# Will this change to a Trainium2 kernel pass its check?

The kernel runs 3 model parts in a row (qwen306, citri, f5) on the 8 cores of one Trainium2 chip. It is written with Tile and Bass and kept as a source tree under src/, which a build step joins into one file. The check builds it, runs it in the instruction-level simulator with the race detector on, and compares the outputs with a reference. The source before the change passes.

## The change

~~~diff
--- a/src/f5/mlp.py
+++ b/src/f5/mlp.py
@@ -7,15 +7,16 @@
 ALU, ACT = mybir.AluOpType, mybir.ActivationFunctionType
 HALVES = slice(0, 4), slice(4, 8)
 DOWN, TURN = (2, 3, 4, 5), (0, 1, 6, 7)
-def mlp(k):
-    f, c = k.f, k.consts
-    with Section(k, "f5_mlp") as s:
+def front(k):
+    with Section(k, "f5_up") as s:
         x16 = project(k, s)
         h, sq, xb = centre(k, s, x16)
-        gelu = up(k, s, h, sq)
-        s.dve.need(xb)
-        down(k, s, gelu)
-        s.ends_at(x16[-1], f["x16"])
+        up(k, s, h, sq)
+        s.ends_at(xb, k.f["xb"], k.f["mod"])
+        s.ends_at(x16[-1], k.f["x16"])
+def back(k):
+    with Section(k, "f5_down") as s:
+        down(k, s)
 def gate(f, chunk, i):
     return f["mod"][:, 8 * chunk + i : 8 * chunk + i + 1]
 def project(k, s):
@@ -103,26 +104,26 @@
             s.dve.need(m, biased[g])
             m = s.dve(nc.vector.tensor_tensor(out=pre, in0=pre, in1=f["bup"][:, four].unsqueeze(2).to_broadcast([128, 4, 64]), op=ALU.add))
             s.act.need(m)
-            out = nc.scalar.activation(f["hid"][:, four, :], pre, ACT.Gelu_apprx_tanh)
+            out = nc.scalar.activation(f[f"hid{g}"][:], pre, ACT.Gelu_apprx_tanh)
         else:
             s.act.need(m, biased[g])
             for i in range(4):
-                out = nc.scalar.activation(f["hid"][:, 4 * g + i, :], pre[:, i, :], ACT.Gelu_apprx_tanh, bias=f["bup"][:, 4 * g + i : 4 * g + i + 1])
+                out = nc.scalar.activation(f[f"hid{g}"][:, i, :], pre[:, i, :], ACT.Gelu_apprx_tanh, bias=f["bup"][:, 4 * g + i : 4 * g + i + 1])
         gelu.append(s.act(out))
+        s.ends_at(gelu[g], f[f"hid{g}"], ar.psum[2 + g // 2])
     for g in range(4):
         k.stream.free(s, f"fup{g}", done[g])
     s.ends_at(done[3], f["h2"], f["sq"])
     s.ends_at(m, f["rsS"], c.cols[2])
     s.ends_at(gelu[3], f["nrm"], f["bup"])
-    return gelu
-def down(k, s, gelu):
+def down(k, s):
     nc, f, c, ar = k.nc, k.f, k.consts, k.arena
     downs = [k.stream.use(s, f"fdown{j}") for j in range(4)]
     y, n = [], KT // PARTS
     def product(i, k0=0, k1=HT):
         for kk in range(k0, k1, 4):
-            s.pe.need(gelu[kk // 4], downs[kk // 4][1])
-        pairs = [(cols(blocks(downs[kk // 4][0].t, 4)[:, kk % 4, :], i), f["hid"][:, kk, :]) for kk in range(k0, k1)]
+            s.pe.need(downs[kk // 4][1])
+        pairs = [(cols(blocks(downs[kk // 4][0].t, 4)[:, kk % 4, :], i), f[f"hid{kk // 4}"][:, kk % 4, :]) for kk in range(k0, k1)]
         return chain(s, cols(ar.bank(DOWN[i // n]), i % n, 64), pairs, first=not k0, more=k1 < HT)
     def turn(part):
         s.pe.need(y[part])
@@ -135,7 +136,6 @@
         product(n * part, 0, 4)
     for k0, parts in ((4, range(3)), (0, (3,)), (4, (3,)), (8, range(4))):
         for part in parts:
-            s.pe.need(gelu[1])
             product(n * part, k0, k0 + 4)
     for part in range(PARTS):
         product(n * part, 12)
@@ -152,5 +152,5 @@
     for j in range(4):
         k.stream.free(s, f"fdown{j}", last)
     s.ends_at(y[-1], f["xb"], f["mod"], f["y2T"], ar.psum[1], ar.psum[2], c.ident)
-    s.ends_at(last, f["hid"])
+    s.ends_at(last, *(f[f"hid{g}"] for g in range(4)))
 
--- a/src/f5/plan.py
+++ b/src/f5/plan.py
@@ -44,7 +44,7 @@
     "x2": (17408, [P, 8, 64], F32),
     "h2": (61440, [P, 8, 66], BF16),
     "bup": (60928, [P, 16], F32),
-    "hid": (67840, [P, 16, 64], BF16),
+    **{f"hid{g}": (67840 + 512 * g, [P, 4, 64], BF16) for g in range(4)},
     "y2T": (69888, [P, 8, 64], BF16),
     "x16": (71168, [P, 8, 64], BF16),
     **{f"y2all{i}": (36864 + 16 * WIDE * i, [64, 8, WIDE], BF16) for i in range(SENDS)},
--- a/src/schedule.py
+++ b/src/schedule.py
@@ -83,10 +83,11 @@
         f5_attention.attention(k)
         late.finish(k)
         x.to_each(f["mR"][:], *((to, f[f"mix{to // 2}"][64 * (to % 2) : 64 * (to % 2) + 64, :]) for to in range(8)), sent=2, ahead=[(y1, 3)], behind=[(y0, 4)])
+        f5_mlp.front(k)
     moves = [[(f[f"y2all{i}"][:], f[f"y2all{i}"][:, 0])] for i in range(SENDS)]
     outs = others(*moves)
     with exchange(k, *outs, stream="out", sems=SENDS) as x:
-        f5_mlp.mlp(k)
+        f5_mlp.back(k)
         qwen_output.store(k, "A")
         citri_output.store(k)
         qwen_output.store(k, "B")
~~~

## Review

The diff splits mlp into front and back, drops mlp's explicit need on xb and down's explicit needs on gelu, and puts ends_at in their place. What do project, centre and up in src/f5/mlp.py return and record, and which engines write xb, x16 and the tiles that the second section reads?

~~~text
$ cat -n src/f5/mlp.py | sed -n '1,80p'
1	from concourse import mybir
2	from src.common.mm import blocks, chain, cols, turn_blocks
3	from src.common.norm import mean_over_width, rstd_diagonal, spread
4	from src.common.order import Section
5	from src.common.warm import warm
6	from src.f5.config import EPS, GATE_A, GATE_M, HT, KT, PARTS, SENDS, SHIFT_M, WARM, WIDE
7	ALU, ACT = mybir.AluOpType, mybir.ActivationFunctionType
8	HALVES = slice(0, 4), slice(4, 8)
9	DOWN, TURN = (2, 3, 4, 5), (0, 1, 6, 7)
10	def mlp(k):
11	    f, c = k.f, k.consts
12	    with Section(k, "f5_mlp") as s:
13	        x16 = project(k, s)
14	        h, sq, xb = centre(k, s, x16)
15	        gelu = up(k, s, h, sq)
16	        s.dve.need(xb)
17	        down(k, s, gelu)
18	        s.ends_at(x16[-1], f["x16"])
19	def gate(f, chunk, i):
20	    return f["mod"][:, 8 * chunk + i : 8 * chunk + i + 1]
21	def project(k, s):
22	    nc, f, ar = k.nc, k.f, k.arena
23	    wo = [k.stream.use(s, f"fwo{j}") for j in range(2)]
24	    nc.scalar.preload_act_table(ACT.Gelu_apprx_tanh)
25	    s.dve(nc.vector.tensor_copy(f["h2"][:, :, 64:65], f["mod"][:, 8 * SHIFT_M : 8 * SHIFT_M + 8].unsqueeze(2)))
26	    warm(k, s, WARM["mix"], 5)
27	    mix = []
28	    for who, copy, half, bank in ((s.act, nc.scalar.copy, HALVES[0], 4), (s.dve, nc.vector.tensor_copy, HALVES[1], 7)):
29	        wide = ar.bank16(bank)[:, 0:256]
30	        turned = s.pe(turn_blocks(s, wide, [f["mR"][:, r, :] for r in range(half.start, half.stop)]))
31	        who.need(turned)
32	        mix += [who(copy(f["mA"][:, half, :], wide.rearrange("p (r t) -> p r t", t=64)))] * 4
33	    s.ends_at(turned, f["mR"])
34	    s.pe.need(*[x for _, x in wo])
35	    x16 = []
36	    for g in range(4):
37	        bank, pair = ar.bank(g), range(2 * g, 2 * g + 2)
38	        for i in pair:
39	            m = chain(s, cols(bank, i % 2, 64), [(cols(blocks(wo[r // 4][0].t, 4)[:, r % 4, :], i), f["mA"][:, r, :]) for r in range(KT)], mix)
40	            if i == 0:
41	                s.sp.need(s.pe(m))
42	        last = s.pe(m)
43	        s.dve.need(last)
44	        for i in pair:
45	            x2 = s.dve(nc.vector.scalar_tensor_tensor(out=f["x2"][:, i, :], in0=cols(bank, i % 2, 64), scalar=gate(f, GATE_A, i), in1=f["xb"][:, i, :], op0=ALU.mult, op1=ALU.add))
46	        s.act.need(x2)
47	        x16.append(s.act(nc.scalar.copy(f["x16"][:, pair[0] : pair[1] + 1, :], f["x2"][:, pair[0] : pair[1] + 1, :])))
48	    for j in range(2):
49	        k.stream.free(s, f"fwo{j}", last)
50	    s.ends_at(last, f["mA"])
51	    return x16
52	def centre(k, s, x16):
53	    nc, f = k.nc, k.f
54	    acc = k.arena.bank(0)[:, 0:64]
55	    mean = mean_over_width(k, s, acc, [f["x16"][:, i, :] for i in range(KT)], x16)
56	    warm(k, s, WARM["square"], 5)
57	    s.dve.need(mean)
58	    wide = lambda ap: ap.unsqueeze(2).to_broadcast([128, 4, 64])
59	    h, sq = [], []
60	    for a in HALVES:
61	        m = s.dve(nc.vector.scalar_tensor_tensor(out=f["cen"][:, a, :], in0=acc.unsqueeze(1).to_broadcast([128, 4, 64]), scalar=-1.0, in1=f["x2"][:, a, :], op0=ALU.mult, op1=ALU.add))
62	        s.act.need(m)
63	        sq.append(s.act(nc.scalar.activation(f["sq"][:, a, :], f["cen"][:, a, :], ACT.Square)))
64	        s.dve.need(m)
65	        h.append(s.dve(nc.vector.tensor_tensor(out=f["h2"][:, a, 0:64], in0=f["cen"][:, a, :], in1=wide(f["mod1"][:, 8:16][:, a]), op=ALU.mult)))
66	    xb = s.dve(nc.vector.tensor_tensor(out=f["xb"][:], in0=f["x2"][:], in1=f["mb"][:, 8:16].unsqueeze(2).to_broadcast([128, KT, 64]), op=ALU.add))
67	    s.ends_at(h[1], f["mod1"])
68	    s.ends_at(sq[1], f["cen"])
69	    s.ends_at(xb, f["x2"], f["mb"])
70	    return h, sq, xb
71	def up(k, s, h, sq):
72	    nc, f, c, ar = k.nc, k.f, k.consts, k.arena
73	    items = [k.stream.use(s, f"fup{g}") for g in range(4)]
74	    def tiles(g, some, k0=0, k1=KT):
75	        s.pe.need(items[g][1])
76	        for i in some:
77	            pairs = [(cols(blocks(items[g][0].t, KT)[:, kk, :], i), f["h2"][:, kk, 0:65]) for kk in range(k0, k1)]
78	            m = chain(s, cols(ar.bank(4 + g), i, 65), pairs, [h[kk // 4] for kk in range(k0, k1)], first=not k0, more=k1 < KT)
79	        return m
80	    def bias(g):
~~~

Lines 21 to 70 show that project and centre return x16 and xb, that xb is written on DVE at line 66, and that line 41 makes SP wait on PE. In up and down, below those lines, which engine reads hid, xb and mod, which banks are used, and what does the second section wait on?

~~~text
$ cat -n src/f5/mlp.py | sed -n '80,158p'
80	    def bias(g):
81	        s.dve.need(done[g])
82	        added, four = ar.bank(4 + g)[:, 0:260].rearrange("p (k n) -> p k n", k=4)[:, :, 64], slice(4 * g, 4 * g + 4)
83	        return s.dve(nc.vector.tensor_tensor(out=f["bup"][:, four], in0=added, in1=c.span("f5_b_up")[:, four], op=ALU.add))
84	    for k0 in (0, 4):
85	        for g in range(4):
86	            tiles(g, (0,), k0, k0 + 4)
87	    rest = rstd_diagonal(k, s, [f["sq"][:, i, :] for i in range(KT)], [sq[i // 4] for i in range(KT)], 64, 1.0, EPS, 1, f["rs"], f["dg"])
88	    next(rest)
89	    done = [s.pe(tiles(g, range(1, 4))) for g in range(2)]
90	    biased = [bias(0)]
91	    rstd, m = spread(k, s, f["dg"], 64, 1, next(rest))
92	    s.dve.need(m)
93	    m = s.dve(nc.vector.tensor_copy(f["rsS"][:], rstd))
94	    done += [s.pe(tiles(g, range(1, 4))) for g in (2, 3)]
95	    wide, gelu = f["rsS"][:].unsqueeze(1).to_broadcast([128, 4, 64]), []
96	    for g in range(4):
97	        if g:
98	            biased.append(bias(g))
99	        pre, four = f["nrm"][:, 4 * (g % 2) : 4 * (g % 2) + 4, :], slice(4 * g, 4 * g + 4)
100	        s.dve.need(done[g], m, gelu[g - 2] if g > 1 else None)
101	        m = s.dve(nc.vector.tensor_tensor(out=pre, in0=ar.bank(4 + g)[:, 0:260].rearrange("p (k n) -> p k n", k=4)[:, :, 0:64], in1=wide, op=ALU.mult))
102	        if g % 2:
103	            s.dve.need(m, biased[g])
104	            m = s.dve(nc.vector.tensor_tensor(out=pre, in0=pre, in1=f["bup"][:, four].unsqueeze(2).to_broadcast([128, 4, 64]), op=ALU.add))
105	            s.act.need(m)
106	            out = nc.scalar.activation(f["hid"][:, four, :], pre, ACT.Gelu_apprx_tanh)
107	        else:
108	            s.act.need(m, biased[g])
109	            for i in range(4):
110	                out = nc.scalar.activation(f["hid"][:, 4 * g + i, :], pre[:, i, :], ACT.Gelu_apprx_tanh, bias=f["bup"][:, 4 * g + i : 4 * g + i + 1])
111	        gelu.append(s.act(out))
112	    for g in range(4):
113	        k.stream.free(s, f"fup{g}", done[g])
114	    s.ends_at(done[3], f["h2"], f["sq"])
115	    s.ends_at(m, f["rsS"], c.cols[2])
116	    s.ends_at(gelu[3], f["nrm"], f["bup"])
117	    return gelu
118	def down(k, s, gelu):
119	    nc, f, c, ar = k.nc, k.f, k.consts, k.arena
120	    downs = [k.stream.use(s, f"fdown{j}") for j in range(4)]
121	    y, n = [], KT // PARTS
122	    def product(i, k0=0, k1=HT):
123	        for kk in range(k0, k1, 4):
124	            s.pe.need(gelu[kk // 4], downs[kk // 4][1])
125	        pairs = [(cols(blocks(downs[kk // 4][0].t, 4)[:, kk % 4, :], i), f["hid"][:, kk, :]) for kk in range(k0, k1)]
126	        return chain(s, cols(ar.bank(DOWN[i // n]), i % n, 64), pairs, first=not k0, more=k1 < HT)
127	    def turn(part):
128	        s.pe.need(y[part])
129	        rows = ar.bank16(TURN[part])[0:64, 0 : 128 * n]
130	        to = f[f"y2all{part * SENDS // PARTS}"]
131	        s.act.need(s.pe(turn_blocks(s, rows, [f["y2T"][:, i, :] for i in range(n * part, n * part + n)])))
132	        m = s.act(nc.scalar.copy(cols(to[:, 0, :], part % (PARTS // SENDS), 128 * n), rows))
133	        s.ends_at(m, to, ar.psum[0], ar.psum[3])
134	    for part in range(3):
135	        product(n * part, 0, 4)
136	    for k0, parts in ((4, range(3)), (0, (3,)), (4, (3,)), (8, range(4))):
137	        for part in parts:
138	            s.pe.need(gelu[1])
139	            product(n * part, k0, k0 + 4)
140	    for part in range(PARTS):
141	        product(n * part, 12)
142	        for i in range(n * part + 1, n * part + n):
143	            m = product(i)
144	        last = s.pe(m)
145	        s.dve.need(last)
146	        for i in range(n * part, n * part + n):
147	            m = s.dve(nc.vector.scalar_tensor_tensor(out=f["y2T"][:, i, :], in0=cols(ar.bank(DOWN[part]), i % n, 64), scalar=gate(f, GATE_M, i), in1=f["xb"][:, i, :], op0=ALU.mult, op1=ALU.add))
148	        y.append(m)
149	        if part:
150	            turn(part - 1)
151	    turn(PARTS - 1)
152	    for j in range(4):
153	        k.stream.free(s, f"fdown{j}", last)
154	    s.ends_at(y[-1], f["xb"], f["mod"], f["y2T"], ar.psum[1], ar.psum[2], c.ident)
155	    s.ends_at(last, f["hid"])
~~~

Lines 120 to 155 show DVE reading xb and mod at 147 and PE reading hid at 125, and line 9 has banks 2 to 5 as DOWN and 0, 1, 6, 7 as TURN; the list gelu and the mark xb named the writers of hid and xb. Section, imported from src.common.order, now has to order them by ends_at: where is it defined, and who calls ends_at, starts_at or ends?

~~~text
$ grep -rnE 'class Section|def ends_at|\.ends\b|\.after\b|def need|add_dep|starts|tile_release|begins' src
src/qwen306/late.py:13:    def need(self, s, lane, *keys):
src/common/order.py:12:    def need(self, *marks):
src/common/order.py:17:class Section:
src/common/order.py:25:        self.dmas, self.ends, self.done = {}, {}, {}
src/common/order.py:35:    def ends_at(self, mark, *tensors):
src/common/order.py:37:            self.ends[id(t)] = (t, mark)
src/common/order.py:40:            for t, mark in self.ends.values():
src/build.py:4:The walk starts at src/main.py. In the joined file each module's top-level names get the module's path as a prefix, so two
src/build.py:175:    def needs(a, b, seen):  # whether loading a needs b loaded first
~~~

The grep places Section and ends_at at lines 17 and 35 of src/common/order.py, with ends keyed by id of the tensor at line 37. Hazards opened: PE reading hid before gelu, DVE reading xb before line 66, PE overwriting banks 4 to 7 before DVE reads them, and a block on an engine in the new order. How does Section consume and release these marks?

~~~text
$ cat -n src/common/order.py | sed -n '1,60p'
1	from typing import NamedTuple
2	class Mark(NamedTuple):
3	    lane: object
4	    n: int
5	class Lane:
6	    def __init__(self, engine, sem):
7	        self.engine, self.sem, self.n, self.seen = engine, sem, 0, {}
8	    def __call__(self, inst):
9	        inst.then_inc(self.sem, 1)
10	        self.n += 1
11	        return Mark(self, self.n)
12	    def need(self, *marks):
13	        for m in marks:
14	            if m is not None and self.seen.get(m.lane, 0) < m.n:
15	                self.engine.wait_ge(m.lane.sem, m.n)
16	                self.seen[m.lane] = m.n
17	class Section:
18	    def __init__(self, kit, name):
19	        self.kit, self.name, nc = kit, name, kit.nc
20	        self.pe = Lane(nc.tensor, kit.sems["pe"])
21	        self.act = Lane(nc.scalar, kit.sems["act"])
22	        self.dve = Lane(nc.vector, kit.sems["dve"])
23	        self.pool = Lane(nc.gpsimd, kit.sems["pool"])
24	        self.sp = Lane(nc.sync, kit.sems["sp"])
25	        self.dmas, self.ends, self.done = {}, {}, {}
26	    def __enter__(self):
27	        self.guard = self.kit.tc.tile_critical(name=self.name, done=self.done)
28	        self.guard.__enter__()
29	        return self
30	    def dma(self, sem, out, in_, engine=None):
31	        lane = self.dmas.setdefault(id(sem), Lane(None, sem))
32	        (engine or self.kit.nc.sync).dma_start(out=out, in_=in_).then_inc(sem, 16)
33	        lane.n += 16
34	        return Mark(lane, lane.n)
35	    def ends_at(self, mark, *tensors):
36	        for t in tensors:
37	            self.ends[id(t)] = (t, mark)
38	    def __exit__(self, *exc):
39	        if exc[0] is None:
40	            for t, mark in self.ends.values():
41	                self.done.setdefault((mark.lane.sem, mark.n), []).append(t[:])
42	            for lane in (self.pe, self.act, self.dve, self.pool, self.sp, *self.dmas.values()):
43	                if lane.n:
44	                    self.done.setdefault((lane.sem, lane.n), [])
45	        return self.guard.__exit__(*exc)
~~~

The diff moves front inside the exchange block in src/schedule.py, after x.to_each, and leaves back in the next exchange. Which sections and exchanges stand before and after this hunk, which run between front and back, and what do the objects called late, x and outs do in that span?

~~~text
$ cat -n src/schedule.py | sed -n '40,110p'
40	    k.rank(POOL)
41	    k.stream.fill("down0")
42	    vectors(k)
43	    with exchange(k, q["mixRB"][:], q["mixRA"][:], sems=2) as x:
44	        Woven(k).run()
45	        k.stream.fill("cup02")
46	        own_x(k)
47	        for sem, half in enumerate("BA"):
48	            x.all_to_all([tuple(q[f"mix{side}{half}"][:].rearrange("p r h t -> p r (h t)") for side in "RS")], "R p S f -> S p R f", sem=sem)
49	    k.rank(DVE)
50	    k.rank(SP)
51	    qmlp.own_pass(k)
52	    with exchange(k, q["partR0"][:], q["partR1"][:], k.t["eA"][:], sems=3) as x:
53	        qmlp.partner_pass(k, x)
54	        qmlp.finish(k)
55	        k.stream.fill("cse1")
56	        halo.gather(k, x, 2)
57	def citri(k):
58	    t, f = k.t, k.f
59	    mod = (f["mod"][:].rearrange("p (r f) -> p r f", r=8), f["modS"][:], "R p f -> S p R f")
60	    y0 = qwen_output.rows(k, "A")
61	    with exchange(k, t["parts"][:], mod[0], *others(y0), sems=3) as x:
62	        block(k, 0)
63	        k.stream.fill("cup12")
64	        x.to_zero(y0, sem=2)
65	        sums(k, x)
66	        x.all_gather(mod, sem=1)
67	    gate(k, 0, "fup0")
68	    entry = [(f["hA"][:].rearrange("p r k t -> p r (k t)"), f["hS"][:].rearrange("p k t -> p (k t)"), "R p f -> S p R f"), (f["rsA"][:], f["rsS"][:], "R p f -> S p R f")]
69	    with exchange(k, t["parts"][:], *(out for out, _, _ in entry), sems=3) as x:
70	        block(k, 1)
71	        k.stream.fill("fup1")
72	        sums(k, x)
73	        gate(k, 1, None, lambda s, i, ready: setup.mean(k, s, i, ready))
74	        f5_attention.centre(k)
75	        x.gather_each(entry[0], sem=1)
76	        f5_attention.norm(k, lambda s: citri_output.own_rows(k, s), "fup3")
77	        x.gather_each(entry[1], sem=2, wait=True)
78	def f5(k):
79	    f, q, y1, y0 = k.f, k.q, citri_output.rows(k), qwen_output.rows(k, "B")
80	    with exchange(k, f["mR"][:], q["partRL"][:], *others(y1, y0), sems=5) as x:
81	        x.to_partner((q["partRL"][:], q["partSL"][:]), sem=1)
82	        f5_attention.qkv(k)
83	        f5_attention.attention(k)
84	        late.finish(k)
85	        x.to_each(f["mR"][:], *((to, f[f"mix{to // 2}"][64 * (to % 2) : 64 * (to % 2) + 64, :]) for to in range(8)), sent=2, ahead=[(y1, 3)], behind=[(y0, 4)])
86	    moves = [[(f[f"y2all{i}"][:], f[f"y2all{i}"][:, 0])] for i in range(SENDS)]
87	    outs = others(*moves)
88	    with exchange(k, *outs, stream="out", sems=SENDS) as x:
89	        f5_mlp.mlp(k)
90	        qwen_output.store(k, "A")
91	        citri_output.store(k)
92	        qwen_output.store(k, "B")
93	        x.enter_zero(*outs)
94	        x.to_zero(*moves, entered=True)
95	    f5_output.store(k)
~~~

Line 27 of src/common/order.py hands a dictionary called done to tile_critical, and lines 35 to 44 fill it from the marks, so the release point of each tensor rests on that; src/schedule.py line 80 opens an exchange on mR and partRL that now also encloses front, which reads mR. Where are exchange, its to_each and its waits and clears defined?

~~~text
$ grep -rnE 'def |class |sem_clear|wait_ge|tile_critical|wait=|drain' src/common/exchange.py
5:class Slots:
6:    def __init__(self, slot, others):
9:    def of(out):
11:def others(*moves):
14:def exchange(k, *outs, stream=None, sems=1):
17:class Group:
18:    def __init__(self, k, cc):
20:    def all_to_all(self, pairs, pattern, sem=0):
23:    def all_gather(self, *moves, sem=0):
26:    def gather_each(self, *moves, sem=0, wait=False):
30:    def arms(self):
33:            def route(to, frm=me, arm=arm, rank=rank):
38:    def to_partner(self, *moves, sem=0):
46:    def to_each(self, out, *moves, sem=0, sent, ahead=(), behind=()):
59:    def enter_zero(self, *outs):
63:    def to_zero(self, *moves, sem=0, entered=False):
69:    def collect(self, arm, rank, route, move, got):
~~~

The grep gives the methods of src/common/exchange.py, to_each at line 46 and exchange at 14. How does an exchange hold its out tile mR, which front now reads inside the block at mlp.py line 30, until the remote data has come, and what does leaving the block do, given that the block encloses front?

~~~text
$ cat -n src/common/exchange.py | sed -n '1,80p'
1	from contextlib import contextmanager
2	from concourse import mybir
3	from concourse.replica_groups import CoreAddress, get_dma_mask_from_physical, logical_to_physical_core_id
4	ALL = [list(range(8))]
5	class Slots:
6	    def __init__(self, slot, others):
7	        self.slot, self.others = slot, others
8	    @staticmethod
9	    def of(out):
10	        return out if isinstance(out, Slots) else Slots(lambda r: out[:, r], [out[:, 1:]])
11	def others(*moves):
12	    return [ap for move in moves for out, _ in move for ap in Slots.of(out).others]
13	@contextmanager
14	def exchange(k, *outs, stream=None, sems=1):
15	    with k.tc.collective(replica_groups=ALL, shared_outs=list(outs), sems=sems, stream=stream, alternate_barrier_sems=True) as cc:
16	        yield Group(k, cc)
17	class Group:
18	    def __init__(self, k, cc):
19	        self.k, self.cc = k, cc
20	    def all_to_all(self, pairs, pattern, sem=0):
21	        inc = sum(self.cc.remote_dma_broadcast_einops(out, src, remote_sem=self.cc.sems[sem], rearrange=pattern) for out, src in pairs)
22	        self.cc.wait_inc(self.cc.sems[sem], inc, acquire=[out for out, _ in pairs])
23	    def all_gather(self, *moves, sem=0):
24	        inc = sum(self.cc.remote_dma_broadcast_einops(out, src, remote_sem=self.cc.sems[sem], repeat=pattern) for out, src, pattern in moves)
25	        self.cc.wait_inc(self.cc.sems[sem], inc, acquire=[out for out, _, _ in moves])
26	    def gather_each(self, *moves, sem=0, wait=False):
27	        for got, (out, src, pattern) in zip(self.cc.sems[sem:], moves):
28	            inc = self.cc.remote_dma_broadcast_einops(out, src, remote_sem=got, repeat=pattern)
29	            self.cc.wait_inc(got, inc, acquire=[out], block_collective=wait and out is moves[-1][0])
30	    def arms(self):
31	        for arm in self.k.tc.SwitchCoreId([mybir.EngineType.Pool]):
32	            rank, me = arm.logical % 8, arm.pa.phys
33	            def route(to, frm=me, arm=arm, rank=rank):
34	                phys = logical_to_physical_core_id(arm.logical - rank + to, arm.node_id_4)
35	                at = CoreAddress.from_physical(phys)
36	                return dict(pid=at.pnc, routing_id=at.rid, dma_engine_mask=get_dma_mask_from_physical(frm, phys))
37	            yield arm, rank, route
38	    def to_partner(self, *moves, sem=0):
39	        for _, rank, route in self.arms():
40	            way = route(rank ^ 1)
41	            for got, (out, src) in zip(self.cc.sems[sem:], moves):
42	                self.cc.remote_dma(out, src, remote_sem=got, **way)
43	            inc = way["dma_engine_mask"].bit_count()
44	        for got, (out, _) in zip(self.cc.sems[sem:], moves):
45	            self.cc.wait_inc(got, inc, acquire=[out])
46	    def to_each(self, out, *moves, sem=0, sent, ahead=(), behind=()):
47	        for arm, rank, route in self.arms():
48	            for move, got in ahead:
49	                self.collect(arm, rank, route, move, self.cc.sems[got])
50	            for to, src in moves:
51	                self.cc.remote_dma(out[:, rank], src, remote_sem=self.cc.sems[sem], local_sem=self.cc.sems[sent], **route(to))
52	            for move, got in behind:
53	                self.collect(arm, rank, route, move, self.cc.sems[got])
54	            total = sum(route(to)["dma_engine_mask"].bit_count() for to, _ in moves)
55	            peers = [logical_to_physical_core_id(arm.logical - rank + r, arm.node_id_4) for r in range(8)]
56	            inc = sum(route(rank, frm=p)["dma_engine_mask"].bit_count() for p in peers)
57	        self.cc.wait_inc(self.cc.sems[sem], inc, acquire=[out])
58	        self.cc.wait_inc(self.cc.sems[sent], total, acquire_for_writing=[src for _, src in moves])
59	    def enter_zero(self, *outs):
60	        for _, rank, _ in self.arms():
61	            if not rank:
62	                self.cc.wait_entry_barrier(synchronizes=list(outs))
63	    def to_zero(self, *moves, sem=0, entered=False):
64	        for arm, rank, route in self.arms():
65	            if not rank and not entered:
66	                self.cc.wait_entry_barrier(synchronizes=others(*moves))
67	            for got, move in zip(self.cc.sems[sem:], moves):
68	                self.collect(arm, rank, route, move, got)
69	    def collect(self, arm, rank, route, move, got):
70	        if rank:
71	            for out, src in move:
72	                self.cc.remote_dma(Slots.of(out).slot(rank), src, remote_sem=got, **route(0))
73	        else:
74	            peers = [logical_to_physical_core_id(arm.logical + r, arm.node_id_4) for r in range(1, 8)]
75	            inc = sum(route(0, frm=p)["dma_engine_mask"].bit_count() for p in peers)
76	            self.cc.wait_inc(got, inc * len(move), acquire=others(move))
~~~

Lines 1 to 80 of src/common/exchange.py were sought to show how mR is held; the block itself comes from the chip library, as does tile_critical. Where in lib/concourse are remote_exchange or collective blocks, tile_critical and the handling of done and of out tiles defined?

~~~text
$ grep -rnE 'tile_critical|tile_exchange|remote_exchange|collective_group|def .*exchange|class .*Exchange' lib/concourse
(library or docs, not printed)
~~~

Lines 46 to 58 of exchange.py show wait_inc acquiring mR on sem 0 and the mix sources on the sent semaphore before front. The library search named tile_rust.pyi line 849 for tile_critical and line 673 on a section without done=, and tile.py line 660. What do the lines from 845 on say of entry, done and which engines wait?

~~~text
$ cat -n lib/concourse/tile_rust.pyi | sed -n '846,924p'
(library or docs, not printed)
~~~

The stub of tile_critical was opened to learn how done releases tensors. The other side is the exchange that now encloses front: where does lib/concourse/tile.py define collective, wait_inc with acquire and block_collective, and what happens on leaving the block?

~~~text
$ grep -rnE 'def collective|def wait_inc|block_collective|acquire_for_writing|alternate_barrier_sems|exit barrier|tile_critical' lib/concourse/tile.py
(library or docs, not printed)
~~~

The stub at lines 849 to 855 gave only the signature, so it left open which engines wait at entry; lines 727 to 806 of lib/concourse/tile.py hold wait_inc, which on one of a block's own semaphores (not a kept one) and without block_collective executes nothing itself. Lines 120 and 124 of mlp.py take DMA marks from stream.use, now in a new section whose lanes start at zero: where are those marks made, and by which section?

~~~text
$ grep -rnE 'def (use|fill|free|issue|load|start|take|turn)\b|s\.dma\(|dma_start|return .*(None|Mark|mark)|self\.(items|marks|live|slots|ready|queue|order|loads|sems|held|tiles|filled|next|where|now|used|at)\b|tile_critical' src/common
src/common/kit.py:11:        self.sems = {n: tc.alloc_semaphore(f"lane_{n}") for n in LANES}
src/common/kit.py:12:        self.loads = [tc.alloc_semaphore(f"load{i}") for i in range(12)]
src/common/arena.py:14:        self.warm = self.at("warm", [P, 512], BF16, KEEP + 4480)
src/common/arena.py:25:        return {n: self.at(f"{prefix}_{n}", shape, dtype, base + off) for n, (off, shape, dtype) in table.items()}
src/common/stream.py:8:        self.at = self.t = self.sem = self.mark = self.section = self.freed = None
src/common/stream.py:12:        self.sems = [kit.tc.alloc_semaphore(f"ring{i}") for i in range(SEMS)]
src/common/stream.py:13:        self.items, self.order, self.issued, self.head = {}, [], 0, 0
src/common/stream.py:16:            self.items[name] = item = Item(name, cols, parts, name in long)
src/common/stream.py:17:            item.at, item.sem = elsewhere.get(name), self.sems[len(self.order) % SEMS]
src/common/stream.py:22:            self.order.append(item)
src/common/stream.py:25:        return [o for o in self.order[: self.order.index(item)] if o.at < end and item.at < o.at + 2 * o.cols]
src/common/stream.py:26:    def fill(self, last):
src/common/stream.py:30:        while self.issued < len(self.order):
src/common/stream.py:31:            item = self.order[self.issued]
src/common/stream.py:38:                item.mark = s.dma(item.sem, out, src, engine)
src/common/stream.py:50:    def use(self, s, name):
src/common/stream.py:51:        item = self.items[name]
src/common/stream.py:53:        return item, (item.mark if item.section is s else None)
src/common/stream.py:54:    def free(self, s, name, mark):
src/common/stream.py:55:        self.items[name].freed = (s, mark)
src/common/stream.py:56:        s.ends_at(mark, self.items[name].t)
src/common/order.py:11:        return Mark(self, self.n)
src/common/order.py:27:        self.guard = self.kit.tc.tile_critical(name=self.name, done=self.done)
src/common/order.py:32:        (engine or self.kit.nc.sync).dma_start(out=out, in_=in_).then_inc(sem, 16)
src/common/order.py:34:        return Mark(lane, lane.n)
src/common/consts.py:18:        self.where, self.used = {}, [0, 0, 0]
src/common/consts.py:32:        self.where[name] = (page, self.used[page], n)
src/common/consts.py:33:        self.used[page] += n
src/common/consts.py:34:        assert self.used[page] <= P, name
src/common/consts.py:35:        return self.where[name]
src/common/consts.py:42:            mark = s.dma(sem, self.rows[page][r : r + n, 0:width], flat.rearrange("(r f) -> r f", f=width), engine)
src/common/consts.py:44:        return mark
src/common/consts.py:46:        nc, n = self.kit.nc, self.used[page]
src/common/consts.py:57:        return mark
src/common/consts.py:59:        page, r, _ = self.where[name]
src/common/consts.py:62:        page, r, n = self.where[name]
src/common/consts.py:65:        page, r, _ = self.where[name]
src/common/consts.py:66:        rows = self.used[page]
src/common/attend.py:18:    def turn(self, t):
~~~

Line 53 of src/common/stream.py returns a mark only if the item was issued in the same section, so a mark from an earlier section is not reused, though the lines from fill at 26 up to use at 50 are read only in part. Among lib/concourse/tile.py lines 727 to 806, how does a wait_inc that executes nothing order a reader of mR or a writer over mix inside the block, and what does it hold?

~~~text
$ cat -n lib/concourse/tile.py | sed -n '735,808p'
(library or docs, not printed)
~~~

For an acquire= buffer that the peers wrote, the docstring of wait_inc puts what the core reads or writes there after the call behind the arrivals, also where the wait executes nothing itself, so front may read mR inside the block. Placement in src/f5/plan.py, most of the lines from fill up to use in src/common/stream.py, and the code of tile_critical stay unread and open. Does the changed kernel pass the check?

## Verdict

1. The change cuts section f5_mlp into f5_up, inside the first exchange, and f5_down, in the next one; hid becomes four tiles.
2. Before, mlp.py lines 16, 124 and 138 called need on xb and gelu. Now ends_at gives these marks to done (order.py lines 35 to 45), and Tile likely makes f5_down wait at them.
3. hid{g} carries gelu[g], the mark after its last activation. The offsets 67840 + 512 g each hold 4 x 64 x 2 = 512 bytes, so the parts adjoin without overlap, inside the old range.
4. xb and mod carry line 66. The reads of mod at lines 25 and 45 are on DVE ahead of it.
5. Banks 4 to 7: psum[2] keeps gelu[1] and psum[3] gelu[3], since a later mark replaces the earlier one. Each follows the DVE reads at lines 83 and 101 through lines 100 to 108. psum[1] gets no early mark in f5_up, so it likely waits for the whole section.
6. stream.use returns no mark from another section (stream.py line 53), so no stale count is awaited.
7. mR: wait_inc at exchange.py line 57 precedes front, and by the docstring of wait_inc a read of a peer-written acquire= buffer after that call waits for the arrivals; front comes after it, inside the block. The sends at line 51 precede front, so no cycle between cores shows.
8. Open: other tenants of plan.py, stream.fill, and the lowering of done. The greatest risk is step 2; it likely holds, because sections already hand tiles on this way.

Forecast: passes.

## The check

~~~text
tile_stack_qwen306_citri_f5.py: 34 modules, 2153 lines
Relative error of output 0 in the simulator: 3.196e-03
Relative error of output 1 in the simulator: 3.697e-03
Relative error of output 2 in the simulator: 4.525e-03
1 passed
~~~

## What the pass rests on

The run passed with relative errors of 3.196e-03 to 4.525e-03, so the marks or what stands behind them did suffice. psum[1] is written by the first product of f5_down and has no mark in f5_up, which may mask an early mark on hid. What do docs/ say of done= in tile_critical for named and unnamed tensors?

~~~text
$ grep -rnE 'done=|`done`|tile_critical' docs
(library or docs, not printed)
~~~

The search of docs/ concerned the meaning of done for unnamed tensors. How does src/common/arena.py place the psum tiles and banks, so that it is clear whether psum[1] holds banks 2 and 3 and whether f5_down reaches it first?

~~~text
$ grep -rnE 'psum|def |bank' src/common/arena.py
9:    def __init__(self, nc, stack):
15:        self.psum = [nc.alloc_psum_tensor(f"pair{i}", [P, 1024], F32) for i in range(4)]
16:    def at(self, name, shape, dtype, offset):
24:    def plan(self, table, prefix, base=WORK):
26:    def bank(self, i):
27:        return self.psum[i // 2][:, (i % 2) * 512 : (i % 2 + 1) * 512]
28:    def bank16(self, i):
29:        return self.bank(i).bitcast(BF16)
~~~

The page docs/trainium-docs/programming-models/02-tile.md, lines 118 to 160, treats critical sections and left-out tensors, and arena.py line 27 makes psum[1] the pair of banks 2 and 3. What does that page say of a tile listed at a mark, of one left out, and of who waits at the entry of the next section?

~~~text
$ cat -n docs/trainium-docs/programming-models/02-tile.md | sed -n '118,164p'
(library or docs, not printed)
~~~

The page says, for a section with done=, that later code which relies on what the body did with a listed tile waits for the listed value, while work that touches a tensor missing from done= is held until everything ahead of it is done, if the body writes this tensor or it was placed by hand. f5_up writes banks 2 and 3 in project and lists psum[1] on no line read so far. Which lines of src/ list psum tiles at ends_at, and do the norm helpers list psum[0] or psum[1]?

~~~text
$ grep -rnE 'ends_at\(.*psum|psum\[' src
src/citri/mix.py:55:    s.ends_at(cen, ar.psum[0], t["mean"])
src/citri/mix.py:66:    s.ends_at(m, t["cx0"], t["cx1"], k.arena.psum[0])
src/citri/mix.py:117:        s.ends_at(spreaded, ar.psum[1])
src/citri/mix.py:139:        s.ends_at(m, t["rstd"], ar.psum[3])
src/citri/mix.py:188:        s.ends_at(m, ar.psum[0], ar.psum[2], *([t["yb"]] if b else []))
src/citri/mix.py:193:            s.ends_at(kept, ar.psum[3])
src/citri/mix.py:204:        s.ends_at(m, t[f"cx{g}"], k.arena.psum[AHEAD[g] // 2])
src/citri/output.py:13:        s.ends_at(m, t["y1all"], ar.psum[3])
src/citri/gate.py:16:        s.ends_at(self.got[g], k.arena.psum[AHEAD[g] // 2])
src/citri/gate.py:29:        s.ends_at(s.pe(m), self.k.arena.psum[0], *(t[x] for x in ("cx0", "cx1", "cy0", "cy1", "g16", "dg1")), self.k.consts.ones)
src/citri/gate.py:77:        s.ends_at(ex, ar.psum[2])
src/qwen306/mlp.py:50:    s.ends_at(read[-1], ar.psum[0])
src/qwen306/mlp.py:51:    s.ends_at(prod[-1], q["sil"], ar.psum[1], *([q["rb"]] if late else []))
src/qwen306/mlp.py:78:                s.ends_at(m, q["h2S"], ar.psum[2])
src/qwen306/mlp.py:97:            s.ends_at(m, part, ar.psum[bank // 2])
src/qwen306/mlp.py:120:            s.ends_at(y[-1], ar.psum[bank // 2])
src/qwen306/attention.py:35:        return ar.psum[u % 2], (keys, exp.get(u - 2), exp.get(u - 3), second, x.ev_q[7], x.ev_q[6])
src/qwen306/late.py:27:        s.ends_at(m, h, k.arena.psum[bank // 2])
src/qwen306/late.py:35:        s.ends_at(m, sil, self.k.arena.psum[bank // 2])
src/qwen306/late.py:41:        s.ends_at(m, hid, self.sil(g), self.k.arena.psum[bank // 2])
src/qwen306/late.py:62:        s.ends_at(m, q["xL"], self.k.arena.psum[bank // 2])
src/qwen306/late.py:73:        s.ends_at(m, to, k.arena.psum[bank // 2])
src/common/norm.py:32:    s.ends_at(m, diag, k.consts.ones32, k.arena.psum[bank // 2])
src/common/warm.py:6:        s.ends_at(s.pe(m), k.arena.warm, k.arena.psum[bank // 2])
src/common/arena.py:27:        return self.psum[i // 2][:, (i % 2) * 512 : (i % 2 + 1) * 512]
src/common/consts.py:56:        s.ends_at(mark, self.cols[page], self.rows[page], self.ident, self.kit.arena.psum[bank // 2])
src/f5/mlp.py:113:        s.ends_at(gelu[g], f[f"hid{g}"], ar.psum[2 + g // 2])
src/f5/mlp.py:134:        s.ends_at(m, to, ar.psum[0], ar.psum[3])
src/f5/mlp.py:154:    s.ends_at(y[-1], f["xb"], f["mod"], f["y2T"], ar.psum[1], ar.psum[2], c.ident)
src/f5/setup.py:27:    s.ends_at(m, f["spread"], f["cnat"], f["c32"], f["cosT"], f["sinT"], ar.psum[3])
src/f5/setup.py:76:        s.ends_at(m, f["bias"], k.arena.psum[1], c.cols[2])
src/f5/setup.py:95:    s.ends_at(s.pe(m), k.arena.psum[1], k.consts.ones)
src/f5/attention.py:13:        s.ends_at(m, f["hS"], ar.psum[1], k.t["y1T"])
src/f5/attention.py:26:        s.ends_at(m, f["rsS"], f["sq"], ar.psum[3], f["hS"])
src/f5/attention.py:83:    s.ends_at(out[1], *(f[n] for n in ("t1", "t2", "turn", "cosT", "sinT", "qkT")), ar.psum[2])
src/f5/attention.py:85:    s.ends_at(read, ar.psum[0], ar.psum[1])
src/f5/attention.py:130:        self.exp[i] = s.act(self.k.nc.scalar.activation(self.f["probT"][:, i % 2, :], self.k.arena.psum[1 + i % 2][:, :], ACT.Exp))
src/f5/attention.py:172:        s.ends_at(self.scaled[last], f["rinv"], k.arena.psum[3])
src/f5/attention.py:176:        s.ends_at(self.peak[last, 1], k.arena.psum[0])
src/f5/attention.py:177:        s.ends_at(self.exp[last - 1], k.arena.psum[1])
(41 lines in all)
~~~

The search of src/ concerned who lists the psum pairs. The page also speaks of a warning when a section keeps its drains because a written tensor is left out; does check.log hold such a warning for f5_up or f5_down, or any other word on these sections?

~~~text
$ grep -rnE 'f5_up|f5_down|[Ww]arning|WARN|drain|leaves out' check.log
1:WARNING: tile_critical section (traced at src/common/order.py:28) still waits and drains, because done= leaves out timed_kernel/ident_97, pair1
~~~

The src/ list shows psum[1] at ends_at in f5/mlp.py only at line 154, inside down. check.log line 1 warns that one section still waits and drains because pair1 and ident_97 are left out; it is likely f5_up, so its drain may cover hid as well. With the drain gone and hid marked at done[g] on PE, does f5_down still read hid safely?

The order that carries the change is that PE in f5_down reads hid after the Gelu activations on ACT in f5_up. It stands on two supports: the marks gelu[g], and likely the drain of f5_up, since done leaves out pair1 and ident_97. The patch lists both left-out tensors at x16[-1], after the last read of bank 3, and moves just the hid tiles to the PE marks done[g]; psum[2] and psum[3] keep the gelu marks. The first products into bank 2 should then read hid0 with no wait on the Gelu activations on ACT, as an unordered access.

~~~diff
--- a/src/f5/mlp.py
+++ b/src/f5/mlp.py
@@ -13,7 +13,7 @@
         h, sq, xb = centre(k, s, x16)
         up(k, s, h, sq)
         s.ends_at(xb, k.f["xb"], k.f["mod"])
-        s.ends_at(x16[-1], k.f["x16"])
+        s.ends_at(x16[-1], k.f["x16"], k.arena.psum[1], k.consts.ident)
 def back(k):
     with Section(k, "f5_down") as s:
         down(k, s)
@@ -110,7 +110,8 @@
             for i in range(4):
                 out = nc.scalar.activation(f[f"hid{g}"][:, i, :], pre[:, i, :], ACT.Gelu_apprx_tanh, bias=f["bup"][:, 4 * g + i : 4 * g + i + 1])
         gelu.append(s.act(out))
-        s.ends_at(gelu[g], f[f"hid{g}"], ar.psum[2 + g // 2])
+        s.ends_at(gelu[g], ar.psum[2 + g // 2])
+        s.ends_at(done[g], f[f"hid{g}"])
     for g in range(4):
         k.stream.free(s, f"fup{g}", done[g])
     s.ends_at(done[3], f["h2"], f["sq"])
~~~

The build accepts the kernel without the drain warning, and the run likely ends in a data race, a RaceCondition between an activation on ACT that writes a hid tile and a product on PE that reads it.

~~~text
tile_stack_qwen306_citri_f5.py: 34 modules, 2154 lines
E   concourse.bass_interp.WorkerRaceCondition: Worker process crashed during simulation: 1 (exit code 1), 2 (exit code 1), 3 (exit code 1), 4 (exit code 1), 5 (exit code 1), 6 (exit code 1), 7 (exit code 1), 8 (exit code 1)
E   Worker 1 raised bass_rust.RaceCondition: Single-core race (core 0)
E   READ(timed_kernel/f_hid0_253) without proper synchronization with prior op WRITE(timed_kernel/f_hid0_253) which is Activation instruction #208, but this READ is only synchronized with Activation instructions through #207.
E   Prior Instruction I-13371 : ACT Activation wait:S[lane_dve]>=379 out=[dt.bfloat16@timed_kernel/f_hid0_253_set:[[256, 128], [1, 64]]] in=[dt.float32@timed_kernel/f_nrm_227_set:[[512, 128], [1, 64]], dt.float32@timed_kernel/f_bup_252_set:[[16, 128], [1, 1]], 1, 0] func=ActivationFunctionType.Gelu_apprx_tanh  layer=timed_kernel
E   Current Instruction I-13425 :  PE Matmult wait:S[lane_pe]>=207 out=[dt.float32@pair1_set:[[1024, 128], [1, 64]]] in=[dt.bfloat16@timed_kernel/f_hid0_253_set:[[256, 128], [1, 64]], dt.bfloat16@timed_kernel/w_fdown0_305_set:[[4096, 128], [1, 128]]] start_tensor_calc=True stop_tensor_calc=False tile_size=(128, 128) tile_position=(0, 0)  layer=timed_kernel
E   Prior WRITE AP: PhysicalAccessPattern(ap=[[256, 128], [1, 64]], offset=0, dtype=dt.bfloat16, dynamic_ap_info=None, memref='timed_kernel/f_hid0_253', memsetref='timed_kernel/f_hid0_253_set', shape_register=None, bass_ap=None)
E   Current READ AP: PhysicalAccessPattern(ap=[[256, 128], [1, 64]], offset=0, dtype=dt.bfloat16, dynamic_ap_info=None, memref='timed_kernel/f_hid0_253', memsetref='timed_kernel/f_hid0_253_set', shape_register=None, bass_ap=None)
E   Shadow view of prior WRITE:2678
E   Shadow view of current READ:2678
E   Prior Instruction Traceback:
E     File "test_sim_stack_qwen306_citri_f5.py", line 1161, in test_tile_stack_qwen306_citri_f5
E       _rtest()
E     File "test_sim_stack_qwen306_citri_f5.py", line 867, in test_tile_stack_qwen306_citri_f5
E       _ret = tile_stack_qwen306_citri_f5_kernel(tc, ins, outs)
E     File "src/main.py:12, in tile_stack_qwen306_citri_f5_kernel
E       schedule__run(common_kit__Kit(tc, ins, outs, stack))
E     File "src/schedule.py:36, in schedule__run
E       schedule__f5(k)
E     File "src/schedule.py:86, in schedule__f5
E       f5_mlp__front(k)
E     File "src/f5/mlp.py:14, in f5_mlp__front
E       f5_mlp__up(k, s, h, sq)
E     File "src/f5/mlp.py:111, in f5_mlp__up
E       out = nc.scalar.activation(f[f"hid{g}"][:, i, :], pre[:, i, :], f5_mlp__ACT.Gelu_apprx_tanh, bias=f["bup"][:, 4 * g + i : 4 * g + i + 1])
E   Current Instruction Traceback:
E     File "test_sim_stack_qwen306_citri_f5.py", line 1161, in test_tile_stack_qwen306_citri_f5
E       _rtest()
E     File "test_sim_stack_qwen306_citri_f5.py", line 867, in test_tile_stack_qwen306_citri_f5
E       _ret = tile_stack_qwen306_citri_f5_kernel(tc, ins, outs)
E     File "src/main.py:12, in tile_stack_qwen306_citri_f5_kernel
E       schedule__run(common_kit__Kit(tc, ins, outs, stack))
E     File "src/schedule.py:36, in schedule__run
E       schedule__f5(k)
E     File "src/schedule.py:90, in schedule__f5
E       f5_mlp__back(k)
E     File "src/f5/mlp.py:19, in f5_mlp__back
E       f5_mlp__down(k, s)
E     File "src/f5/mlp.py:137, in f5_mlp__down
E       product(n * part, 0, 4)
E     File "src/f5/mlp.py:128, in product
...
E     File "src/common/mm.py:5, in common_mm__chain
E       m = s.kit.nc.tensor.matmul(acc, lhs, rhs, start=first and i == 0, stop=not more and i == len(pairs) - 1)
E   caused by RuntimeError: in instruction I-13425: OpDebugInfo(OpDebugInfoData { op_name: None, tensorizer_id: None, filename: Some("tile_stack_qwen306_citri_f5.py"), lineno: Some(230), bass_funcname: Some("common_mm__chain"), kernel_name: Some("test_tile_stack_qwen306_citri_f5:timed_kernel"), 
E   (The other workers' errors are in this exception's `raised`, and on stderr.)
1 failed
~~~

## Why

In src/f5/mlp.py, PE in f5_down reads the hid tiles that Gelu activations on ACT wrote in f5_up. Without PE's explicit need on gelu, the passing version lists each hid{g} at gelu[g]; its log warns that one section, likely f5_up, still drains because done= leaves out pair1 and ident_97. The failed run listed both tensors and moved hid to the PE marks done[g]. It ended in a RaceCondition: a PE Matmult of f5_down read f_hid0, synchronized with ACT only through #207, while the Gelu write was #208. Both changed together, so whether the gelu marks or the drain alone suffice is not isolated.

PE's hid reads held behind needs on gelu in one section, and across two with hid at gelu marks while a section drained; they raced with hid at PE marks and both tensors listed.

Read before the verdict: src/f5/mlp.py:1-80, src/f5/mlp.py:80-158, src/common/order.py:1-60, src/schedule.py:40-110, src/common/exchange.py:1-80, lib/concourse/tile_rust.pyi:846-924, lib/concourse/tile.py:735-808.
